# Will this change to a Trainium2 kernel pass its check?

The kernel runs 3 model parts in a row (wan, longf, mobilellm) on the 8 cores of one Trainium2 chip. It is written with Tile and Bass and kept as a source tree under src/, which a build step joins into one file. The check builds it, runs it in the instruction-level simulator with the race detector on, and compares the outputs with a reference. The source before the change passes.

## The change

~~~diff
--- a/src/common/ffn.py
+++ b/src/common/ffn.py
@@ -1,6 +1,6 @@
 from dataclasses import dataclass, field
 from typing import Callable
-from src.common.kit import BF16
+from src.common.kit import ACT, BF16
 from src.common.matmul import part
 from src.common.pipeline import by_hand
 @dataclass
@@ -12,7 +12,9 @@
     hidden: Callable
     per_bank: int
     acc: str
-    pause: bool = False
+    pair: bool = True
+    resume: bool = False
+    scale: Callable = None
 @dataclass
 class Rows:
     which: str
@@ -20,7 +22,12 @@
     sums: object
     hid: dict = field(default_factory=dict)
     ins: object = None
-def order(count):
+def order(count, pair):
+    if not pair:
+        steps = [(1, 0, 0)]
+        for i in range(1, count):
+            steps += [(1, 0, i), (0, 0, i - 1)]
+        return steps + [(0, 0, count - 1)]
     first = [(1, 0, 0), (1, 0, 1), (0, 0, 0), (1, 1, 0), (1, 1, 1), (0, 1, 0)]
     for i in range(2, count):
         first += [(1, 0, i), (1, 1, i)]
@@ -34,23 +41,22 @@
                  i == 0 and f == 0 and t % spec.per_bank == 0, i == last and f == len(spec.chunks[i]) - 1)
 def run(kit, spec, h, behind=(None, None)):
     name, stream = spec.name, kit.stream
-    kit.cross.swap(f"{name}.h_swap", [_flat_pair(kit, f"{name}.h_far", h)])
+    own, far = Rows("own", h, kit.ps(spec.acc, [128, spec.tiles, spec.n])), None
+    if spec.pair:
+        kit.cross.swap(f"{name}.h_swap", [_flat_pair(kit, f"{name}.h_far", h)])
+        far = Rows("far", kit.live[f"{name}.h_far"], kit.ps(spec.acc, [128, spec.tiles, spec.n]))
     if behind[0]:
         behind[0]()
-    own, far = (Rows(which, x, kit.ps(spec.acc, [128, spec.tiles, spec.n]))
-                for which, x in (("own", h), ("far", kit.live[f"{name}.h_far"])))
-    weights, steps = {}, order(len(spec.chunks))
-    left = {(up, i): 2 for up, _, i in steps}
+    weights, steps = {}, order(len(spec.chunks), spec.pair)
+    left = {(up, i): 1 + spec.pair for up, _, i in steps}
     with by_hand(kit):
         for up, is_far, i in steps:
             rows = far if is_far else own
-            if spec.pause and (up, is_far, i) == (1, 0, len(spec.chunks) - 1):
-                stream.pause()
             if up:
                 if not is_far:
                     weights[i] = {k: stream.take(f"{name}.{k}{i}", keep=True) for k in _keys(stream, name, i)}
                 rows.hid[i] = spec.hidden(kit, rows, i, weights[i])
-                if is_far and i == 0 and stream.paused:
+                if spec.resume and is_far and i == 0:
                     stream.resume(rows.ins)
             else:
                 _down(kit, spec, rows, weights[i]["down"], i)
@@ -63,6 +69,8 @@
                 for k in weights[i]:
                     if (k != "down") == bool(up):
                         stream.free(f"{name}.{k}{i}")
+    if not spec.pair and behind[1]:
+        behind[1]()
     return own.sums
 def _keys(stream, name, i):
     return [k for k in ("gate", "up", "down") if stream.has(f"{name}.{k}{i}")]
@@ -70,10 +78,15 @@
     return tuple(x[:].rearrange("p a b -> p (a b)") for x in (kit.live[far], own))
 def _send(kit, spec, far):
     out = kit.sb(f"{spec.name}.ff_out", [128, spec.tiles, spec.n], BF16)
-    for i, t in enumerate(range(0, spec.tiles, spec.per_bank)):
-        at = slice(t, min(t + spec.per_bank, spec.tiles))
+    scale = spec.scale(kit) if spec.scale else None
+    step = 1 if spec.scale else spec.per_bank
+    for i, t in enumerate(range(0, spec.tiles, step)):
+        at = slice(t, min(t + step, spec.tiles))
+        by = {"scale": scale[:, at]} if spec.scale else {}
         if i % 2:
-            kit.nc.scalar.copy(out=out[:, at], in_=far.sums[:, at])
+            kit.nc.scalar.activation(out=out[:, at], in_=far.sums[:, at], func=ACT.Copy, **by)
+        elif spec.scale:
+            kit.nc.vector.tensor_scalar_mul(out=out[:, at], in0=far.sums[:, at], scalar1=scale[:, at])
         else:
             kit.nc.vector.tensor_copy(out=out[:, at], in_=far.sums[:, at])
     kit.cross.swap(f"{spec.name}.ff_swap", [_flat_pair(kit, f"{spec.name}.ff_far", out)])
--- a/src/common/shards.py
+++ b/src/common/shards.py
@@ -2,8 +2,7 @@
 HALF = "hbm"
 CORES = 8
 GROUPS = 4
-FFN = {(layer, name) for layer, names in (("wan", ("w_up", "w_down", "b_up")), ("longf", ("w_up", "w_down", "b_up")),
-                                          ("mobilellm", ("w_gate", "w_up", "w_down"))) for name in names}
+FFN = {(layer, name) for layer, names in (("wan", ("w_up", "w_down", "b_up")), ("mobilellm", ("w_gate", "w_up", "w_down"))) for name in names}
 CHIP = [list(range(CORES))]
 def spec():
     by_group_cols = ("wan_w_q", "wan_w_k", "wan_w_v", "wan_w_ck", "wan_w_cv")
--- a/src/common/stream.py
+++ b/src/common/stream.py
@@ -34,10 +34,11 @@
         return [(slice(0, 128), i, kit.ins[n][:, at].rearrange("(t p) c -> p t c", p=128)) for i, n in enumerate(names)]
     return Load(key, (128, len(names), kts, 128), parts)
 class Stream:
-    def __init__(self, kit, loads, ring_bytes, lanes):
+    def __init__(self, kit, loads, ring_bytes, lanes, holds):
         self.kit, self.loads, self.ring_bytes = kit, loads, ring_bytes
         self.index = {load.key: i for i, load in enumerate(loads)}
-        self.begun, self.next, self.last, self.paused, self.gate = 0, 0, None, False, None
+        self.begun, self.next, self.last, self.gate = 0, 0, None, None
+        self.holds = [self.index[key] for key in holds] + [len(loads)]
         self.tiles, self.live, self.at = {}, {}, 0
         self.sems, self.lane = [kit.tc.alloc_semaphore(f"stream{i}") for i in range(lanes)], 0
     def has(self, key):
@@ -67,14 +68,13 @@
             done.update({(sem, n): [t] for sem, n in counts.items()})
         self.tiles[i], self.live[i], self.at = t, (lo, hi), hi
     def run_ahead(self, most=None):
-        end = len(self.loads) if most is None else self.index[most] + 1
-        while self.begun < end and not self.paused and (place := self._place(self.begun)):
+        end = self.holds[0] + 1 if most is None else self.index[most] + 1
+        while self.begun < min(end, len(self.loads)) and (place := self._place(self.begun)):
             self._start(self.begun, *place)
             self.begun += 1
-    def pause(self):
-        self.paused = True
     def resume(self, after):
-        self.paused, self.gate = False, after.ins.name
+        self.holds.pop(0)
+        self.gate = after.ins.name
         self.run_ahead()
     def take(self, key, keep=False):
         i = self.index[key]
@@ -82,7 +82,7 @@
         if self.last is not None:
             self.free(self.last)
         self.run_ahead()
-        assert i in self.tiles, f"{key} is needed while the stream pauses"
+        assert i in self.tiles, f"{key} is needed while the stream is held"
         self.next, self.last = i + 1, None if keep else key
         return self.tiles.pop(i)
     def free(self, key):
--- a/src/longf/config.py
+++ b/src/longf/config.py
@@ -4,7 +4,7 @@
 E = 64
 ROWS = 640
 TILES = ROWS // 128
-FF_HERE = 3072 // 2
+FF = 3072
 FF_CHUNK = 4
 EPS = 1e-5
 SCALE = 0.125
--- a/src/longf/ffn.py
+++ b/src/longf/ffn.py
@@ -12,13 +12,12 @@
         col = bias[:, c.FF_CHUNK * i + f:c.FF_CHUNK * i + f + 1]
         kit.live["longf.gelu"] = rows.ins = nc.scalar.activation(out=hid[:, f, :], in_=ps[:, f, :], func=ACT.Gelu_apprx_tanh, bias=col)
     return hid
-SPEC = ffn.Spec("longf", c.KT, c.N, chunks(), _hidden, c.KT, "lacc", pause=True)
+SPEC = ffn.Spec("longf", c.KT, c.N, chunks(), _hidden, c.KT, "lacc", pair=False)
 def run(kit, behind):
     nc, x1, res = kit.nc, kit.live["longf.x1"], kit.live["longf.res"]
     sums = ffn.run(kit, SPEC, x1, behind)
     norms.tables(kit, kit.live["longf.gelu"])
     nc.vector.tensor_tensor(out=res[:], in0=sums[:], in1=res[:], op=ALU.add)
-    nc.vector.tensor_tensor(out=res[:], in0=kit.live["longf.ff_far"][:], in1=res[:], op=ALU.add)
     y = kit.sb("longf.y", [128, c.KT, c.N], BF16)
     norms.layer(kit, "longf.n2", res[:], c.KT, c.N, c.EPS, kit.col["longf.g_m"], kit.col["longf.b_m"], [y])
 
--- a/src/longf/plan.py
+++ b/src/longf/plan.py
@@ -3,11 +3,11 @@
 from src.common.kit import BF16
 from src.common.stream import pair_columns, rows
 from src.longf import config as c
-COLUMNS = [("b_o", 6), ("g_a", 6), ("b_a", 6), ("b_up", 12), ("b_down", 6), ("g_m", 6), ("b_m", 6)]
+COLUMNS = [("b_o", 6), ("g_a", 6), ("b_a", 6), ("b_up", 24), ("b_down", 6), ("g_m", 6), ("b_m", 6)]
 BANKS = {"lmm": (0, 1, 2), "lqkv": (0, 1, 2, 3), "lsc": (0, 1), "ltp": (2, 3), "lmix": (4, 5, 6, 7), "lacc": (6, 7),
          "lup": (0, 1, 2, 3)}
 def chunks():
-    return [[128] * c.FF_CHUNK for _ in range(c.FF_HERE // 128 // c.FF_CHUNK)]
+    return [[128] * c.FF_CHUNK for _ in range(c.FF // 128 // c.FF_CHUNK)]
 def loads():
     out = [pair_columns("longf.qkv", ["longf_w_q", "longf_w_k", "longf_w_v"], c.KT, c.PAIRS),
            rows("longf.o", "longf_w_o", 0, c.KT, 0, c.D)]
@@ -16,21 +16,18 @@
         out.append(rows(f"longf.down{i}", "longf_w_down", c.FF_CHUNK * i, c.FF_CHUNK, 0, c.D))
     return out
 INBOX = [("longf.xs", [128, 8, c.KT, c.N], BF16, "wan.out", "longf.qkv"), ("longf.mixes", [128, 8, c.N], BF16, "wan.out", "longf.out")]
-INBOX += [(f"longf.{n}_far", [128, c.KT, c.N], BF16, "wan.out", "longf.ffn") for n in ("h", "ff")]
 STAGE = [("longf.stage", [8, c.N, c.D])]
 def buffers():
     tile = 2 * c.KT * c.N
     return [
         Buf("longf.masks", 512, "wan.out", "longf.attend"), Buf("longf.q", 4 * c.ROWS, "wan.out", "longf.attend"),
         Buf("longf.pair_bias_rows", 256, "wan.norm", "wan.out"), Buf("longf.pair_bias", 12, "wan.out", "longf.attend"),
-        Buf("longf.x_own", tile, "longf.qkv", "longf.out"),
         Buf("longf.k", 2 * c.ROWS, "longf.qkv", "longf.attend"), Buf("longf.vT", 2 * c.ROWS, "longf.qkv", "longf.qkv"),
         Buf("longf.v", 2 * c.ROWS, "longf.qkv", "longf.attend"),
         Buf("longf.small", 16, "longf.attend", "longf.attend", 4), Buf("longf.p", 768, "longf.attend", "longf.attend", 3),
         Buf("longf.pT", 768, "longf.attend", "longf.attend", 3), Buf("longf.mix", 16 * c.N, "longf.attend", "longf.ffn"),
         Buf("longf.res", 2 * tile, "longf.qkv", "longf.ffn"), Buf("longf.x1", tile, "longf.out", "longf.ffn"),
         Buf("longf.hid_own", 2 * c.FF_CHUNK * c.N, "longf.ffn", "longf.ffn", 3),
-        Buf("longf.hid_far", 2 * c.FF_CHUNK * c.N, "longf.ffn", "longf.ffn", 3), Buf("longf.ff_out", tile, "longf.ffn", "mobilellm.qkv"),
         Buf("longf.y", tile, "longf.ffn", "mobilellm.out"), Buf("longf.yrow", 2 * c.D, "longf.emit", "mobilellm.ffn"),
     ] + norms.buffers("longf.n1", c.KT, c.N, "longf.out", "longf.out") + norms.buffers("longf.n2", c.KT, c.N, "longf.ffn", "longf.ffn")
 
--- a/src/longf/qkv.py
+++ b/src/longf/qkv.py
@@ -10,10 +10,7 @@
     return column.unsqueeze(2).to_broadcast([128, column.shape[1], n])
 def gather(kit):
     nc, x = kit.nc, kit.live["longf.x"]
-    own = kit.sb("longf.x_own", [128, c.KT, c.N], BF16)
-    nc.vector.tensor_copy(out=own[:], in_=x)
-    kit.cross.gather("longf.x", [(kit.live["longf.xs"][:].rearrange("p r t i -> p r (t i)"),
-                                  own[:].rearrange("p t i -> p (t i)"))])
+    kit.cross.gather("longf.x", [(kit.live["longf.xs"][:], x)], "R p t i -> S p R t i")
     res = kit.sb("longf.res", [128, c.KT, c.N], F32)
     nc.gpsimd.tensor_tensor(out=res[:], in0=x, in1=over_rows(kit.col["longf.b_o"]), op=ALU.add)
 def _project(kit, w, which):
--- a/src/schedule.py
+++ b/src/schedule.py
@@ -30,6 +30,7 @@
 from src.mobilellm import plan as mobile_plan
 from src.mobilellm import qkv as mobile_qkv
 RING_BYTES, LANES = 8 * 12288, 4
+HOLDS = ("wan.cq2", "wan.down1", "longf.down1", "mobilellm.q2")
 LIMIT = 200 * 1024
 STAGES = ["begin", "wan.mod", "wan.norm", "wan.qkv", "wan.attend", "wan.mix", "wan.out", "wan.cross", "wan.cout",
           "wan.ffn", "longf.qkv", "wan.emit", "longf.attend", "longf.out", "longf.ffn", "mobilellm.norm", "mobilellm.qkv",
@@ -41,7 +42,7 @@
     bufs += columns.buffers("later", "wan.norm", "wan.out", "mobilellm.ffn")
     banks = wan_plan.BANKS | longf_plan.BANKS | mobile_plan.BANKS
     kit.arena = Arena(tc, STAGES, bufs, banks, RING_BYTES, LIMIT)
-    kit.stream = Stream(kit, [*wan_plan.loads(), *longf_plan.loads(), *mobile_plan.loads()], RING_BYTES, LANES)
+    kit.stream = Stream(kit, [*wan_plan.loads(), *longf_plan.loads(), *mobile_plan.loads()], RING_BYTES, LANES, HOLDS)
     kit.cross = Exchange(kit)
     kit.cross.open(wan_plan.INBOX, [], wan_plan.EXCHANGES)
     return kit
@@ -90,7 +91,7 @@
     wan_mix.run(kit)
     kit.cross.open(wan_plan.INBOX_2 + longf_plan.INBOX + mobile_plan.INBOX,
                    wan_plan.STAGE + longf_plan.STAGE + mobile_plan.STAGE,
-                   ["wan.h_swap", "wan.ff_swap", "longf.x", "wan.emit", "longf.mix", "longf.h_swap", "longf.ff_swap", "mobilellm.kv",
+                   ["wan.h_swap", "wan.ff_swap", "longf.x", "wan.emit", "longf.mix", "mobilellm.kv",
                     "longf.emit", "mobilellm.h_swap", "mobilellm.ff_swap", "mobilellm.emit"])
     wan_cross_kv.scale(kit)
     wan_out.self_attention(kit)
--- a/src/wan/ffn.py
+++ b/src/wan/ffn.py
@@ -15,7 +15,7 @@
         kit.live["wan.gelu"] = rows.ins = nc.scalar.activation(out=hid[:width, f, :], in_=ps[:width, f, :], func=ACT.Gelu_apprx_tanh, bias=col)
     assert n <= c.FF_CHUNK
     return hid
-SPEC = ffn.Spec("wan", c.KT, c.OWN, chunks(), _hidden, 4, "acc", pause=True)
+SPEC = ffn.Spec("wan", c.KT, c.OWN, chunks(), _hidden, 4, "acc", resume=True, scale=lambda kit: kit.col["wan.gate2"])
 def run(kit):
     nc, xT = kit.nc, kit.live["wan.xT"]
     h = kit.sb("wan.h2", [128, c.KT, c.OWN], BF16)
@@ -28,7 +28,6 @@
         nc.vector.scalar_tensor_tensor(out=xT[:, t, :], in0=sums[:, t, :], scalar=gate[:, t:t + 1], in1=xT[:, t, :],
                                        op0=ALU.mult, op1=ALU.add)
     y, far = kit.sb("wan.y", [128, c.KT, c.OWN], BF16), kit.live["wan.ff_far"]
-    for t in range(c.KT):
-        nc.vector.scalar_tensor_tensor(out=y[:, t, :], in0=far[:, t, :], scalar=gate[:, t:t + 1], in1=xT[:, t, :],
-                                       op0=ALU.mult, op1=ALU.add)
+    for t in (slice(0, 6), slice(6, 12)):
+        nc.vector.tensor_tensor(out=y[:, t], in0=far[:, t], in1=xT[:, t], op=ALU.add)
 
--- a/src/wan/out_proj.py
+++ b/src/wan/out_proj.py
@@ -4,21 +4,22 @@
 def _project(kit, name, pairs_of, finish):
     for g in range(3):
         w, ps = kit.stream.take(f"wan.{name}{g}"), kit.ps("mm", [128, 4, c.OWN])
-        if (name, g) == ("co", 2):
-            kit.stream.pause()
         for i in range(4):
             chain(kit.nc, ps[:, i, :], pairs_of(w, slice(128 * i, 128 * i + 128)))
         for i in range(4):
-            finish(4 * g + i, ps[:, i, :])
+            ins = finish(4 * g + i, ps[:, i, :])
+            if (name, g, i) == ("o", 0, 0):
+                kit.stream.resume(ins)
 def self_attention(kit):
     nc, mixes, xT = kit.nc, kit.live["wan.mixes"], kit.live["wan.xT"]
     gate, xb = kit.col["wan.gate1"], kit.sb("wan.xb", [128, c.KT, c.OWN], BF16)
     def pairs(w, cols):
         return [(w[:, 3 * g + j, cols], mixes[:, 2 * g:2 * g + 2, j, :]) for g in range(4) for j in range(3)]
     def finish(t, ps):
-        nc.vector.scalar_tensor_tensor(out=xT[:, t, :], in0=ps, scalar=gate[:, t:t + 1], in1=xT[:, t, :],
-                                       op0=ALU.mult, op1=ALU.add)
+        ins = nc.vector.scalar_tensor_tensor(out=xT[:, t, :], in0=ps, scalar=gate[:, t:t + 1], in1=xT[:, t, :],
+                                             op0=ALU.mult, op1=ALU.add)
         nc.scalar.copy(out=xb[:, t, :], in_=xT[:, t, :])
+        return ins
     _project(kit, "o", pairs, finish)
 def cross_attention(kit):
     nc, mix, xT, bias = kit.nc, kit.live["wan.cmix"], kit.live["wan.xT"], kit.col["wan.b_co"]
~~~

## Review

The change removes the pair exchange from the longf feed-forward, moves the wan gate into the sender, and replaces pause by a list of holds that resume moves on. It edits src/common/ffn.py most. What are the full loop, the frees and the two behind callbacks in the source before the change?

~~~text
$ cat -n src/common/ffn.py | sed -n '1,79p'
1	from dataclasses import dataclass, field
2	from typing import Callable
3	from src.common.kit import BF16
4	from src.common.matmul import part
5	from src.common.pipeline import by_hand
6	@dataclass
7	class Spec:
8	    name: str
9	    tiles: int
10	    n: int
11	    chunks: list
12	    hidden: Callable
13	    per_bank: int
14	    acc: str
15	    pause: bool = False
16	@dataclass
17	class Rows:
18	    which: str
19	    h: object
20	    sums: object
21	    hid: dict = field(default_factory=dict)
22	    ins: object = None
23	def order(count):
24	    first = [(1, 0, 0), (1, 0, 1), (0, 0, 0), (1, 1, 0), (1, 1, 1), (0, 1, 0)]
25	    for i in range(2, count):
26	        first += [(1, 0, i), (1, 1, i)]
27	        first += [(0, 0, i - 1), (0, 1, i - 1)] if i < count - 1 else [(0, 1, i - 1), (0, 1, i), (0, 0, i - 1), (0, 0, i)]
28	    return first
29	def _down(kit, spec, rows, w, i):
30	    hid, last = rows.hid.pop(i), len(spec.chunks) - 1
31	    for f, width in enumerate(spec.chunks[i]):
32	        for t in range(spec.tiles):
33	            part(kit.nc, rows.sums[:, t, :], w[:width, f, 128 * t:128 * t + 128], hid[:width, f, :],
34	                 i == 0 and f == 0 and t % spec.per_bank == 0, i == last and f == len(spec.chunks[i]) - 1)
35	def run(kit, spec, h, behind=(None, None)):
36	    name, stream = spec.name, kit.stream
37	    kit.cross.swap(f"{name}.h_swap", [_flat_pair(kit, f"{name}.h_far", h)])
38	    if behind[0]:
39	        behind[0]()
40	    own, far = (Rows(which, x, kit.ps(spec.acc, [128, spec.tiles, spec.n]))
41	                for which, x in (("own", h), ("far", kit.live[f"{name}.h_far"])))
42	    weights, steps = {}, order(len(spec.chunks))
43	    left = {(up, i): 2 for up, _, i in steps}
44	    with by_hand(kit):
45	        for up, is_far, i in steps:
46	            rows = far if is_far else own
47	            if spec.pause and (up, is_far, i) == (1, 0, len(spec.chunks) - 1):
48	                stream.pause()
49	            if up:
50	                if not is_far:
51	                    weights[i] = {k: stream.take(f"{name}.{k}{i}", keep=True) for k in _keys(stream, name, i)}
52	                rows.hid[i] = spec.hidden(kit, rows, i, weights[i])
53	                if is_far and i == 0 and stream.paused:
54	                    stream.resume(rows.ins)
55	            else:
56	                _down(kit, spec, rows, weights[i]["down"], i)
57	                if is_far and i == len(spec.chunks) - 1:
58	                    _send(kit, spec, far)
59	                    if behind[1]:
60	                        behind[1]()
61	            left[up, i] -= 1
62	            if not left[up, i]:
63	                for k in weights[i]:
64	                    if (k != "down") == bool(up):
65	                        stream.free(f"{name}.{k}{i}")
66	    return own.sums
67	def _keys(stream, name, i):
68	    return [k for k in ("gate", "up", "down") if stream.has(f"{name}.{k}{i}")]
69	def _flat_pair(kit, far, own):
70	    return tuple(x[:].rearrange("p a b -> p (a b)") for x in (kit.live[far], own))
71	def _send(kit, spec, far):
72	    out = kit.sb(f"{spec.name}.ff_out", [128, spec.tiles, spec.n], BF16)
73	    for i, t in enumerate(range(0, spec.tiles, spec.per_bank)):
74	        at = slice(t, min(t + spec.per_bank, spec.tiles))
75	        if i % 2:
76	            kit.nc.scalar.copy(out=out[:, at], in_=far.sums[:, at])
77	        else:
78	            kit.nc.vector.tensor_copy(out=out[:, at], in_=far.sums[:, at])
79	    kit.cross.swap(f"{spec.name}.ff_swap", [_flat_pair(kit, f"{spec.name}.ff_far", out)])
~~~

The lines of src/common/ffn.py showed that the run starts with a swap and frees weights after two uses each. How does gather in src/common/exchange.py lay out its data, and does it accept the third argument that the change now passes in src/longf/qkv.py?

~~~text
$ cat -n src/common/exchange.py | sed -n '1,63p'
1	from contextlib import ExitStack
2	from concourse import mybir
3	from concourse.libnrt import TRN2_NUM_CORES_PER_NODE
4	from src.common import peers
5	from src.common.arena import Buf
6	from src.common.kit import BF16, F32
7	from src.common.shards import CHIP, CORES
8	REPEAT = "R p f -> S p R f"
9	def buffers(inbox):
10	    out = []
11	    for name, shape, dtype, first, last in inbox:
12	        size = 4 if dtype == F32 else 2
13	        for n in shape[1:]:
14	            size *= n
15	        out.append(Buf(name, size, first, last))
16	    return out
17	class Exchange:
18	    def __init__(self, kit):
19	        self.kit, self.stack, self.cc, self.sems, self.sent = kit, ExitStack(), None, {}, {}
20	    def open(self, inbox, stages, names):
21	        kit = self.kit
22	        self.close()
23	        for name, shape, dtype, *_ in inbox:
24	            kit.sb(name, shape, dtype)
25	        for name, shape in stages:
26	            kit.live[name] = kit.nc.dram_tensor(name.replace(".", "_"), shape, BF16)
27	        shared = [kit.live[name][:] for name, *_ in [*inbox, *stages]]
28	        self.cc = self.stack.enter_context(kit.tc.collective(replica_groups=CHIP, shared_outs=shared, sems=len(names)))
29	        self.sems = dict(zip(names, self.cc.sems))
30	    def close(self):
31	        self.stack.close()
32	    def _arms(self, engines=(mybir.EngineType.Pool,)):
33	        for arm in self.kit.tc.SwitchCoreId(list(engines), n=TRN2_NUM_CORES_PER_NODE):
34	            yield arm, arm.logical % CORES
35	    def words(self, name, sends):
36	        cc, sem = self.cc, self.sems[name]
37	        total = sum(cc.remote_dma_broadcast_einops(out, src, remote_sem=sem, **form) for out, src, form in sends)
38	        cc.wait_inc(sem, total, acquire=[out for out, *_ in sends])
39	    def gather(self, name, pairs, pattern=REPEAT):
40	        self.words(name, [(out, src, dict(repeat=pattern)) for out, src in pairs])
41	    def scatter(self, name, pairs, pattern, **sizes):
42	        self.words(name, [(out, src, dict(rearrange=pattern, sizes=sizes)) for out, src in pairs])
43	    def swap(self, name, moves):
44	        cc, sem = self.cc, self.sems[name]
45	        for arm, rank in self._arms():
46	            to = peers.target(arm, rank ^ 1)
47	            for dst, src in moves:
48	                cc.remote_dma(dst, src, remote_sem=sem, **to)
49	        cc.wait_inc(sem, len(moves) * peers.PAIR_ENGINES, acquire=[dst for dst, _ in moves])
50	    def send_to_0(self, name, stage, rows):
51	        cc, sem, nc = self.cc, self.sems[name], self.kit.nc
52	        self.sent[name] = self.sent.get(name, 0) + 1
53	        for arm, rank in self._arms((mybir.EngineType.Pool, mybir.EngineType.SP)):
54	            if rank:
55	                cc.remote_dma(stage[rank], rows, remote_sem=sem, **peers.target(arm, 0))
56	            else:
57	                nc.sync.dma_start(out=stage[0], in_=rows)
58	    def finish_on_0(self, name, stage, store):
59	        cc, sem, sent = self.cc, self.sems[name], self.sent[name]
60	        for arm, rank in self._arms((mybir.EngineType.Pool, mybir.EngineType.SP)):
61	            if not rank:
62	                cc.wait_inc(sem, sent * sum(peers.engines(arm, r, 0) for r in range(1, CORES)), acquire=[stage[1:]])
63	                store()
~~~

Those lines showed gather takes a pattern, and the diff shows that the changed resume pops one hold. Where does src/ take, free, pause, resume or run the stream ahead, and does each of the four holds have one resume?

~~~text
$ grep -rnE 'stream\.|\.pause|\.resume|run_ahead|ffn\.Spec|ffn\.run' src
src/wan/cross_kv.py:25:            self.w = kit.stream.take("wan.ck")
src/wan/cross_kv.py:35:        w, ps = kit.stream.take("wan.cv"), kit.ps("gap", [128, 384])
src/wan/cross.py:13:            w, ps = kit.stream.take(f"wan.cq{g}"), kit.ps("mm", [128, 4, c.OWN])
src/wan/mod.py:12:    w, ps, own = kit.stream.take(f"wan.{key}"), kit.ps(group, [128, 3]), kit.sb("wan.mod_own", [128, 3], F32, turn)
src/wan/ffn.py:18:SPEC = ffn.Spec("wan", c.KT, c.OWN, chunks(), _hidden, 4, "acc", pause=True)
src/wan/ffn.py:26:    sums = ffn.run(kit, SPEC, h)
src/wan/out_proj.py:6:        w, ps = kit.stream.take(f"wan.{name}{g}"), kit.ps("mm", [128, 4, c.OWN])
src/wan/out_proj.py:8:            kit.stream.pause()
src/wan/qkv.py:10:        self.w = kit.stream.take(f"wan.{which}")
src/wan/qkv.py:73:    w = kit.stream.take("wan.v")
src/mobilellm/ffn.py:19:SPEC = ffn.Spec("mobilellm", c.KT, c.N, chunks(), _hidden, 8, "bacc")
src/mobilellm/ffn.py:25:    sums = ffn.run(kit, SPEC, h, behind)
src/mobilellm/out_proj.py:8:        w = kit.stream.take(f"mobilellm.o{j}")
src/mobilellm/attend.py:20:            self.kit.stream.resume(arrived)
src/mobilellm/qkv.py:49:    w, own = kit.stream.take("mobilellm.k"), kit.sb("mobilellm.k_own", [128, 3, c.N], BF16)
src/mobilellm/qkv.py:51:    wv, own_v = kit.stream.take("mobilellm.v"), kit.sb("mobilellm.v_own", [128, 384], BF16)
src/mobilellm/qkv.py:60:        w, wq = kit.stream.take(f"mobilellm.q{j}"), kit.sb("mobilellm.wq", [128, c.KT, c.PER, 2, c.E], BF16, j)
src/schedule.py:54:    kit.stream.run_ahead("wan.mod_in")
src/schedule.py:56:    kit.stream.run_ahead()
src/schedule.py:100:    wan_ffn.run(kit)
src/schedule.py:112:    longf_ffn.run(kit, (y0.send, y0.send))
src/schedule.py:122:    mobile_ffn.run(kit, (y1.send, y1.finish))
src/common/stream.py:40:        self.begun, self.next, self.last, self.paused, self.gate = 0, 0, None, False, None
src/common/stream.py:69:    def run_ahead(self, most=None):
src/common/stream.py:71:        while self.begun < end and not self.paused and (place := self._place(self.begun)):
src/common/stream.py:75:        self.paused = True
src/common/stream.py:77:        self.paused, self.gate = False, after.ins.name
src/common/stream.py:78:        self.run_ahead()
src/common/stream.py:84:        self.run_ahead()
src/common/stream.py:90:        self.run_ahead()
src/common/ffn.py:47:            if spec.pause and (up, is_far, i) == (1, 0, len(spec.chunks) - 1):
src/common/ffn.py:48:                stream.pause()
src/common/ffn.py:51:                    weights[i] = {k: stream.take(f"{name}.{k}{i}", keep=True) for k in _keys(stream, name, i)}
src/common/ffn.py:53:                if is_far and i == 0 and stream.paused:
src/common/ffn.py:54:                    stream.resume(rows.ins)
src/common/ffn.py:65:                        stream.free(f"{name}.{k}{i}")
src/common/ffn.py:68:    return [k for k in ("gate", "up", "down") if stream.has(f"{name}.{k}{i}")]
src/longf/ffn.py:15:SPEC = ffn.Spec("longf", c.KT, c.N, chunks(), _hidden, c.KT, "lacc", pause=True)
src/longf/ffn.py:18:    sums = ffn.run(kit, SPEC, x1, behind)
src/longf/out_proj.py:8:    w, ps = kit.stream.take("longf.o"), kit.ps("lmm", [128, c.KT, c.N])
(42 lines in all)
~~~

The diff's lines of src/schedule.py show that wan_plan supplies loads, banks and inboxes. Which loads stand between wan.o0, wan.cq2 and wan.down1, and which banks and buffers does the wan feed-forward own?

~~~text
$ cat -n src/wan/plan.py | sed -n '1,67p'
1	from src.common import columns, norms
2	from src.common.arena import Buf
3	from src.common.kit import BF16, F32
4	from src.common.stream import my_columns, rows
5	from src.wan import config as c
6	COLUMNS = [("b_q", 3), ("b_k", 3), ("g_qn", 3), ("g_kn", 3), ("b_v", 3), ("b_ck", 3), ("g_ckn", 3),
7	           ("g_cqn", 3), ("b_o", 12), ("b_cq", 12), ("b_co", 12), ("b_cv", 12), ("b_up", 18), ("b_down", 12)]
8	BANKS = {"mm": (0, 1, 2), "tr": (3, 4), "st": (5,), "xt": (0, 1, 2, 3, 4, 5), "sc": (0, 1, 2, 3),
9	         "tp": (4, 5), "mix": (6,), "gap": (7,), "acc": (2, 3, 4, 5, 6, 7), "up": (0, 1)}
10	def chunks():
11	    widths = [min(128, c.FF_HERE - at) for at in range(0, c.FF_HERE, 128)]
12	    return [widths[i:i + c.FF_CHUNK] for i in range(0, len(widths), c.FF_CHUNK)]
13	def loads():
14	    out = [my_columns("wan.mod_in", "wan_w_mod", c.KT, 0, 384)]
15	    out += [rows(f"wan.{n}", f"wan_w_{n}", 0, c.KT, 0, 384) for n in ("k", "q", "v", "ck", "cv")]
16	    out += [my_columns(f"wan.mod_rest{i}", "wan_w_mod", c.KT, 3072 * (i + 1), 384) for i in range(2)]
17	    out += [rows(f"wan.{n}{i}", f"wan_w_{n}", 0, c.KT, 512 * i, 512) for n in ("o", "cq", "co") for i in range(3)]
18	    for i, widths in enumerate(chunks()):
19	        t = c.FF_CHUNK * i
20	        out.append(rows(f"wan.up{i}", "wan_w_up", 0, c.KT, 128 * t, sum(widths)))
21	        out.append(rows(f"wan.down{i}", "wan_w_down", t, len(widths), 0, c.D, widths[-1]))
22	    return out
23	INBOX = [("wan.mod_in", [128, 8, 3], F32, "begin", "wan.norm"), ("wan.mod_rest", [128, 2, 8, 3], F32, "begin", "wan.emit"),
24	         ("wan.ck", [128, 8, 3, 128], BF16, "begin", "wan.cross"),
25	         ("wan.cv", [128, 8, 384], BF16, "begin", "wan.cross"), ("wan.ck_ssqs", [128, 4, 2, 128], F32, "begin", "wan.out"),
26	         ("wan.ssqs_k", [128, 8, 4], F32, "begin", "wan.qkv"), ("wan.ssqs_q", [128, 8, 4], F32, "begin", "wan.attend"), ("wan.kT_far", [128, 3, 512], BF16, "begin", "wan.attend"),
27	         ("wan.v_far", [128, 4, 384], BF16, "begin", "wan.attend"), ("wan.mixes", [128, 8, 3, 64], BF16, "begin", "wan.out")]
28	EXCHANGES = ["wan.mod_in", "wan.mod_rest", "wan.ckv", "wan.ssq_k", "wan.ssq_q", "wan.swap_k", "wan.swap_v", "wan.mix"]
29	STAGE = [("wan.stage", [8, c.OWN, c.D])]
30	INBOX_2 = [(f"wan.{n}_far", [128, c.KT, c.OWN], BF16, "wan.out", "wan.ffn") for n in ("h", "ff")]
31	def buffers():
32	    tile = 2 * c.KT * 128
33	    out = columns.buffers("wan", "begin", "begin", "wan.emit")
34	    out += [
35	        Buf("wan.cond", 256, "begin", "wan.mod"), Buf("wan.condT", 32, "wan.mod", "wan.attend"),
36	        Buf("wan.mod_own", 12, "wan.mod", "wan.attend", 3),
37	        Buf("wan.mod_bias_rows", 256, "begin", "wan.mod"), Buf("wan.mod_bias", 288, "wan.mod", "wan.out"),
38	        Buf("wan.mem", 3072, "wan.norm", "wan.attend"), Buf("wan.memT", tile, "wan.attend", "wan.attend"),
39	        Buf("wan.ck_own", 768, "wan.attend", "wan.mix"), Buf("wan.cv_own", 768, "wan.attend", "wan.mix"),
40	        Buf("wan.ck_sq", 256, "wan.attend", "wan.attend", 3), Buf("wan.ck_ssq", 512, "wan.attend", "wan.mix"),
41	        Buf("wan.ck_gain", 12, "wan.attend", "wan.attend"),
42	        Buf("wan.ck_rstd", 1024, "wan.mix", "wan.cross"),
43	        Buf("wan.xrow", 3072, "begin", "wan.norm", 4), Buf("wan.xhat", 3072, "wan.norm", "wan.norm", 2),
44	        Buf("wan.bn", 96, "wan.norm", "wan.norm", 4), Buf("wan.hT", 4 * tile, "wan.norm", "wan.qkv"),
45	        Buf("wan.trig_rows", 512, "begin", "wan.norm", 2), Buf("wan.trig_twice", 1024, "wan.norm", "wan.norm", 2),
46	        Buf("wan.cos", 1024, "wan.norm", "wan.qkv"), Buf("wan.sin", 1024, "wan.norm", "wan.qkv"),
47	        Buf("wan.pre", 1024, "wan.qkv", "wan.qkv", 3), Buf("wan.sq", 1024, "wan.qkv", "wan.qkv", 3),
48	        Buf("wan.rope.a", 2048, "wan.qkv", "wan.qkv", 2), Buf("wan.rope.b", 2048, "wan.qkv", "wan.qkv", 2),
49	        Buf("wan.qT", 3072, "wan.qkv", "wan.attend"), Buf("wan.kT", 3072, "wan.qkv", "wan.attend"),
50	        Buf("wan.v", 3072, "wan.qkv", "wan.attend"), Buf("wan.ssq_k", 16, "wan.qkv", "wan.attend"), Buf("wan.ssq_q", 16, "wan.qkv", "wan.attend"),
51	        Buf("wan.half", 4, "begin", "wan.attend"),
52	        Buf("wan.ssq_sum", 48, "wan.qkv", "wan.attend", 2),
53	        Buf("wan.rstd_k", 16, "wan.qkv", "wan.qkv"), Buf("wan.rstd_q", 16, "wan.attend", "wan.attend"), Buf("wan.diag", 512, "wan.qkv", "wan.qkv", 2),
54	        Buf("wan.small", 16, "wan.attend", "wan.attend", 4), Buf("wan.p", 2048, "wan.attend", "wan.attend", 3),
55	        Buf("wan.pT", 8192, "wan.attend", "wan.attend", 2), Buf("wan.mix", 3072, "wan.attend", "wan.mix"),
56	        Buf("wan.xown", 3072, "wan.norm", "wan.mix"), Buf("wan.bias_o", 48, "wan.mix", "wan.out"),
57	        Buf("wan.xT", 2 * tile, "wan.mix", "wan.emit"), Buf("wan.xb", tile, "wan.out", "wan.cross"),
58	        Buf("wan.cqT", tile, "wan.cross", "wan.cross"), Buf("wan.cq_sq", tile, "wan.cross", "wan.cross"),
59	        Buf("wan.cq_rstd", 4, "wan.cross", "wan.cross"),
60	        Buf("wan.cs.small", 16, "wan.cross", "wan.cross", 4), Buf("wan.cp", 512, "wan.cross", "wan.cross", 4),
61	        Buf("wan.cpT", 2048, "wan.cross", "wan.cross", 2), Buf("wan.cmix", tile, "wan.cross", "wan.cout"),
62	        Buf("wan.h2", tile, "wan.ffn", "wan.ffn"), Buf("wan.hid_own", 1024, "wan.ffn", "wan.ffn", 3), Buf("wan.hid_far", 1024, "wan.ffn", "wan.ffn", 3),
63	        Buf("wan.ff_out", 2 * c.KT * c.OWN, "wan.ffn", "wan.emit"),
64	        Buf("wan.bias_down", 48, "wan.ffn", "wan.ffn"),
65	        Buf("wan.y", tile, "wan.ffn", "longf.out"), Buf("wan.yrow", 3072, "wan.emit", "mobilellm.norm"),
66	    ]
67	    return out + norms.buffers("wan.n2", c.KT, c.OWN, "wan.ffn", "wan.ffn")
~~~

The same lines of src/schedule.py show that mobile_plan supplies the last loads. Which mobilellm loads follow longf.down1, and where does mobilellm.q2 stand among them?

~~~text
$ cat -n src/mobilellm/plan.py | sed -n '1,52p'
1	from src.common.arena import Buf
2	from src.common.kit import BF16
3	from src.common.stream import Load, rows
4	from src.mobilellm import config as c
5	COLUMNS = [("g_a", 9), ("g_m", 9)]
6	BANKS = {"bmm": (0, 1, 2), "bsc": (0, 1, 2, 3), "btp": (4, 5), "bmix": (6, 7), "bacc": (4, 5, 6, 7), "bup": (0, 1, 2, 3)}
7	def _out_rows(j):
8	    def parts(kit):
9	        w, n = kit.ins["mobilellm_w_o"], c.PER * c.E
10	        return [(slice(64 * b, 64 * b + 64), slice(0, c.PER),
11	                 w[(2 * j + b) * n:(2 * j + b + 1) * n, :].rearrange("(g e) c -> e g c", e=c.E)) for b in range(2)]
12	    return Load(f"mobilellm.o{j}", (128, c.PER, c.D), parts)
13	def chunks():
14	    return [[128] * c.FF_CHUNK for _ in range(c.FF_HERE // 128 // c.FF_CHUNK)]
15	def loads():
16	    out = [rows(f"mobilellm.{n}", f"mobilellm_w_{n}", 0, c.KT, 0, 384) for n in ("k", "v")]
17	    out += [rows(f"mobilellm.q{j}", "mobilellm_w_q", 0, c.KT, 384 * j, 384) for j in range(c.PAIRS)]
18	    out += [_out_rows(j) for j in range(c.PAIRS)]
19	    for i in range(len(chunks())):
20	        out += [rows(f"mobilellm.{n}{i}", f"mobilellm_w_{n}", 0, c.KT, 512 * i, 512) for n in ("gate", "up")]
21	        out.append(rows(f"mobilellm.down{i}", "mobilellm_w_down", c.FF_CHUNK * i, c.FF_CHUNK, 0, c.D))
22	    return out
23	INBOX = [("mobilellm.kT", [128, 8, 3, c.N], BF16, "wan.out", "mobilellm.attend"),
24	         ("mobilellm.v", [128, 9, 384], BF16, "wan.out", "mobilellm.attend")]
25	INBOX += [(f"mobilellm.{n}_far", [128, c.KT, c.N], BF16, "wan.out", "mobilellm.ffn") for n in ("h", "ff")]
26	STAGE = [("mobilellm.stage", [8, c.N, c.D])]
27	def buffers():
28	    tile, six = 2 * c.KT * c.N, 2 * c.HAVE * c.N
29	    return [
30	        Buf("mobilellm.kpos", 4 * c.KEYS, "wan.norm", "wan.out"), Buf("mobilellm.qpos", 4, "wan.norm", "wan.out"),
31	        Buf("mobilellm.mask", 2 * c.KEYS, "wan.out", "mobilellm.attend"),
32	        Buf("mobilellm.trig_rows", 2 * 64, "wan.norm", "wan.out", 2), Buf("mobilellm.trig_wide", 256, "wan.out", "wan.out", 2),
33	        Buf("mobilellm.cos", 2 * c.N, "wan.out", "mobilellm.qkv"), Buf("mobilellm.sin", 2 * c.N, "wan.out", "mobilellm.qkv"),
34	        Buf("mobilellm.n1.xb", six, "mobilellm.norm", "mobilellm.norm"), Buf("mobilellm.n1.rstd", 4 * c.N, "mobilellm.norm", "mobilellm.norm"),
35	        Buf("mobilellm.xs", 2 * six, "mobilellm.norm", "mobilellm.norm"), Buf("mobilellm.h", tile, "mobilellm.norm", "mobilellm.qkv"),
36	        Buf("mobilellm.pre", 2 * 3 * c.N, "mobilellm.qkv", "mobilellm.qkv", 4),
37	        Buf("mobilellm.rope.a", 4 * 3 * c.N, "mobilellm.qkv", "mobilellm.qkv", 2),
38	        Buf("mobilellm.rope.b", 4 * 3 * c.N, "mobilellm.qkv", "mobilellm.qkv", 2),
39	        Buf("mobilellm.k_own", 2 * 3 * c.N, "mobilellm.qkv", "mobilellm.out"), Buf("mobilellm.v_own", 768, "mobilellm.qkv", "mobilellm.out"),
40	        Buf("mobilellm.q", 2 * tile, "wan.out", "mobilellm.attend"), Buf("mobilellm.wq", 2 * c.KT * 384, "mobilellm.qkv", "mobilellm.qkv", 2),
41	        Buf("mobilellm.small", 16, "mobilellm.attend", "mobilellm.attend", 4),
42	        Buf("mobilellm.p", 2 * c.KEYS, "mobilellm.attend", "mobilellm.attend", 3),
43	        Buf("mobilellm.pT", 2 * c.KEYS, "mobilellm.attend", "mobilellm.attend", 3),
44	        Buf("mobilellm.mix", tile, "mobilellm.attend", "mobilellm.out"),
45	        Buf("mobilellm.x1", 2 * tile, "mobilellm.out", "mobilellm.ffn"),
46	        Buf("mobilellm.n2.xb", tile, "mobilellm.ffn", "mobilellm.ffn"), Buf("mobilellm.n2.rstd", 4 * c.N, "mobilellm.ffn", "mobilellm.ffn"),
47	        Buf("mobilellm.xs2", 2 * tile, "mobilellm.ffn", "mobilellm.ffn"), Buf("mobilellm.h2", tile, "mobilellm.ffn", "mobilellm.ffn"),
48	        Buf("mobilellm.act", 4 * 4 * c.N, "mobilellm.ffn", "mobilellm.ffn", 2),
49	        Buf("mobilellm.hid_own", 2 * 4 * c.N, "mobilellm.ffn", "mobilellm.ffn", 3),
50	        Buf("mobilellm.hid_far", 2 * 4 * c.N, "mobilellm.ffn", "mobilellm.ffn", 3), Buf("mobilellm.ff_out", tile, "mobilellm.ffn", "mobilellm.emit"),
51	        Buf("mobilellm.y", tile, "mobilellm.ffn", "mobilellm.emit"), Buf("mobilellm.yrow", 2 * c.D, "mobilellm.emit", "mobilellm.emit"),
52	    ]
~~~

The grep of the stream gave mobilellm/attend.py line 20 as a resume, but it printed 40 of 42 lines, so two lines are cut, likely of src/longf. Which lines in src/longf touch the stream, and is the hold at longf.down1 ever resumed before longf.up2 is taken?

~~~text
$ grep -rnE 'stream|resume|arrived' src/longf
src/longf/plan.py:4:from src.common.stream import pair_columns, rows
src/longf/out_proj.py:8:    w, ps = kit.stream.take("longf.o"), kit.ps("lmm", [128, c.KT, c.N])
src/longf/qkv.py:27:    nc, w, bias = kit.nc, kit.stream.take("longf.qkv"), kit.live["longf.pair_bias"]
src/longf/qkv.py:32:            arrived = nc.scalar.activation(out=k[:, at], in_=ps, func=ACT.Identity, bias=bias[:, 1:2])
src/longf/qkv.py:33:        kit.stream.resume(arrived)
~~~

The grep of the stream pointed to src/mobilellm/attend.py line 20 as a resume on something named arrived. In what class does it stand, and when does it run?

~~~text
$ cat -n src/mobilellm/attend.py | sed -n '1,36p'
1	from src.common import softmax
2	from src.common.kit import BF16
3	from src.common.matmul import chain, part
4	from src.common.pipeline import skewed
5	from src.mobilellm import config as c
6	class _Attention:
7	    def __init__(self, kit):
8	        self.kit, self.row, self.p, self.ps, self.pT = kit, {}, {}, {}, {}
9	        self.mixed = kit.sb("mobilellm.mix", [128, c.KT, c.N], BF16)
10	    def scores(self, i):
11	        kit, live = self.kit, self.kit.live
12	        s, q = kit.ps("bsc", [128, c.KEYS]), live["mobilellm.q"][:, i].rearrange("p b n -> p (b n)")
13	        part(kit.nc, s[:], kit.const["ident"][:], live["mobilellm.mask"][:], True, False)
14	        part(kit.nc, s[:], q, live["mobilellm.kT"][:, :, i // c.PER, :], False, True)
15	        self.p[i] = kit.sb("mobilellm.p", [128, c.KEYS], BF16, i)
16	        self.row[i] = softmax.Rows(kit, "mobilellm", s[:], self.p[i][:], 128, 1.0, i)
17	    def weights(self, i):
18	        arrived = self.row[i].shift()
19	        if i == 0:
20	            self.kit.stream.resume(arrived)
21	        self.row[i].exponentials()
22	    def normalize(self, i):
23	        self.row[i].normalize()
24	        self.ps[i] = softmax.turned(self.kit, "btp", self.p[i], 128, 4, 128)
25	    def evacuate(self, i):
26	        self.pT[i] = self.kit.sb("mobilellm.pT", [128, 4, 128], BF16, i)
27	        softmax.evacuate(self.kit, i, self.pT[i][:], self.ps[i][:], 2)
28	    def mix(self, i):
29	        kit, v, j = self.kit, self.kit.live["mobilellm.v"], i // c.PER
30	        out = kit.ps("bmix", [128, 128])
31	        chain(kit.nc, out[:], [(v[:, 2 * a + 1, 128 * j:128 * j + 128], self.pT[i][:, a, :]) for a in range(4)])
32	        kit.nc.scalar.copy(out=self.mixed[0:64, i], in_=out[0:64, 0:64])
33	        kit.nc.vector.tensor_copy(out=self.mixed[64:128, i], in_=out[64:128, 64:128])
34	def run(kit):
35	    a = _Attention(kit)
36	    skewed(kit, c.KT, [(0, a.scores), (1, a.weights), (2, a.normalize), (3, a.evacuate), (4, a.mix)])
~~~

The change and the printed lines gave four resumes: wan out_proj, the wan feed-forward, longf/qkv.py line 33 and mobilellm/attend.py line 20, matching four holds; the line that adds b_down in longf was not shown. Does src/common/shards.py give each core whole longf weights once longf leaves FFN?

~~~text
$ cat -n src/common/shards.py | sed -n '1,17p'
1	GROUP = ("core_a", "core_b")
2	HALF = "hbm"
3	CORES = 8
4	GROUPS = 4
5	FFN = {(layer, name) for layer, names in (("wan", ("w_up", "w_down", "b_up")), ("longf", ("w_up", "w_down", "b_up")),
6	                                          ("mobilellm", ("w_gate", "w_up", "w_down"))) for name in names}
7	CHIP = [list(range(CORES))]
8	def spec():
9	    by_group_cols = ("wan_w_q", "wan_w_k", "wan_w_v", "wan_w_ck", "wan_w_cv")
10	    by_group = ("wan_b_q", "wan_b_k", "wan_b_v", "wan_g_qn", "wan_g_kn", "wan_b_ck", "wan_g_ckn", "wan_g_cqn")
11	    out = {name: (None, GROUP) for name in by_group_cols}
12	    out |= {name: (GROUP,) for name in by_group}
13	    out |= {"wan_mem": (HALF, None), "wan_cos": (HALF, None), "wan_sin": (HALF, None)}
14	    halves = {"w_up": (None, HALF), "w_gate": (None, HALF), "w_down": (HALF, None), "b_up": (HALF,)}
15	    out |= {f"{layer}_{name}": spec for layer in ("wan", "longf", "mobilellm") for name, spec in halves.items()
16	            if (layer, name) in FFN}
17	    return out
~~~

FFN was the one sharding of longf weights. Hazards to weigh: a larger column table, a strided gather source, ring frees. For the first: does src/common/columns.py have room for 78 later columns, 60 of longf and 18 of mobilellm?

~~~text
$ cat -n src/common/columns.py | sed -n '1,34p'
1	import concourse.bass as bass
2	from src.common import loads
3	from src.common.arena import Buf
4	from src.common.kit import BF16, F32
5	def buffers(name, first, turned, last):
6	    return [Buf(f"{name}.rows", 256, first, turned), Buf(f"{name}.cols", 512, turned, last)]
7	def begin(kit, name, vectors, engine):
8	    rows, at, moves = kit.sb(f"{name}.rows", [128, 128], BF16), 0, []
9	    if any(kit.ins[source].shape[0] % 128 for _, source, _ in vectors):
10	        kit.nc.vector.memset(rows[:], 0.0)
11	    for _, source, n in vectors:
12	        vector, full = kit.ins[source], kit.ins[source].shape[0] // 128
13	        moves.append((rows[at:at + full, :], vector[:128 * full].rearrange("(t p) -> t p", p=128)))
14	        if full < n:
15	            moves.append((rows[at + full:at + n, :vector.shape[0] - 128 * full], vector[128 * full:].unsqueeze(0)))
16	        at += n
17	    loads.start(kit, engine, f"{name}.rows", rows, moves)
18	    kit.live[f"{name}.vectors"] = vectors
19	def turn(kit, name):
20	    vectors, at = kit.live[f"{name}.vectors"], 0
21	    cols = kit.sb(f"{name}.cols", [128, 128], F32)
22	    for key, _, n in vectors:
23	        kit.col[key] = cols[:, at:at + n]
24	        at += n
25	    turn_rows(kit, kit.live[f"{name}.rows"], cols, at)
26	def turn_rows(kit, rows, cols, count):
27	    ps = kit.ps("tr", [128, count], BF16)
28	    kit.nc.tensor.transpose(ps[:], rows[:count, :], kit.const["ident"][:count, :count])
29	    kit.nc.vector.tensor_copy(out=cols[:, :count], in_=ps[:])
30	def begin_pair(kit, name, sources, pairs, engine):
31	    rows, at = kit.sb(f"{name}_rows", [128, 128], BF16), bass.ds(kit.pid(engine) % pairs * 128, 128)
32	    loads.start(kit, engine, name, rows, [(rows[i:i + 1, :], kit.ins[s][at].unsqueeze(0)) for i, s in enumerate(sources)])
33	def turn_pair(kit, name, count):
34	    turn_rows(kit, kit.live[f"{name}_rows"], kit.sb(name, [128, count], F32), count)
~~~

Tables of 128 columns hold the 78, while the line that adds b_down in longf stayed unshown. The printed lines of src/mobilellm/plan.py used c.PAIRS without its value. What are the sizes in the configs, the gate2 source and the place where b_down enters res?

~~~text
$ grep -rnE '^(N|OWN|KT|D|FF[A-Z_]*|ROWS|SEGMENTS|NEXT_FIRST|PAIRS|PER|TILES|HAVE|KEYS|E)\b.*=|def by_hand|gate2|b_down|stack|priority|yield|x1\b|in_order|FF_HERE' src
src/main.py:5:def tile_stack_wan_longf_mobilellm_kernel(tc, ins, outs):
src/wan/config.py:1:D = 1536
src/wan/config.py:2:KT = D // 128
src/wan/config.py:4:ROWS = 1024
src/wan/config.py:8:FF_HERE = 4480 // 2
src/wan/config.py:9:FF_CHUNK = 4
src/wan/config.py:12:SEGMENTS = ((0, 48), (384, 16))
src/wan/config.py:14:OWN = 2 * MINE
src/wan/config.py:15:NEXT_FIRST = 48
src/wan/plan.py:7:           ("g_cqn", 3), ("b_o", 12), ("b_cq", 12), ("b_co", 12), ("b_cv", 12), ("b_up", 18), ("b_down", 12)]
src/wan/plan.py:11:    widths = [min(128, c.FF_HERE - at) for at in range(0, c.FF_HERE, 128)]
src/wan/mod.py:5:TILES = 6 * c.KT
src/wan/mod.py:44:    for i, name in enumerate(("gate1", "shift2", "gain2", "gate2")):
src/wan/ffn.py:23:    gate, extra = kit.col["wan.gate2"], kit.sb("wan.bias_down", [128, c.KT], F32)
src/wan/ffn.py:24:    nc.vector.tensor_tensor(out=extra[:], in0=kit.col["wan.b_down"], in1=gate, op=ALU.mult)
src/mobilellm/config.py:1:D = 1152
src/mobilellm/config.py:2:KT = D // 128
src/mobilellm/config.py:3:HAVE = 6
src/mobilellm/config.py:4:E = 64
src/mobilellm/config.py:5:PAIRS = 3
src/mobilellm/config.py:6:PER = 3
src/mobilellm/config.py:7:FF_HERE = 3072 // 2
src/mobilellm/config.py:8:FF_CHUNK = 4
src/mobilellm/config.py:11:SEGMENTS = ((0, 48), (384, 16))
src/mobilellm/config.py:12:N = 64
src/mobilellm/config.py:13:KEYS = 8 * N
src/mobilellm/plan.py:14:    return [[128] * c.FF_CHUNK for _ in range(c.FF_HERE // 128 // c.FF_CHUNK)]
src/mobilellm/plan.py:45:        Buf("mobilellm.x1", 2 * tile, "mobilellm.out", "mobilellm.ffn"),
src/mobilellm/ffn.py:21:    nc, x1 = kit.nc, kit.live["mobilellm.x1"]
src/mobilellm/ffn.py:23:    norms.rms(kit, "mobilellm.n2", x1[:], c.KT, c.N, c.EPS, c.D, [1] * c.KT, xs[:])
src/mobilellm/ffn.py:27:    nc.vector.tensor_tensor(out=x1[:], in0=sums[:], in1=x1[:], op=ALU.add)
src/mobilellm/ffn.py:28:    nc.vector.tensor_tensor(out=y[:], in0=kit.live["mobilellm.ff_far"][:], in1=x1[:], op=ALU.add)
src/mobilellm/out_proj.py:13:    x1 = kit.sb("mobilellm.x1", [128, c.KT, c.N], F32)
src/mobilellm/out_proj.py:14:    nc.vector.tensor_tensor(out=x1[:, :6], in0=acc[:, :6], in1=x, op=ALU.add)
src/mobilellm/out_proj.py:15:    nc.vector.tensor_tensor(out=x1[:, 6:], in0=acc[:, 6:], in1=x[:, :3], op=ALU.add)
src/NAME:1:stack_wan_longf_mobilellm
src/common/arena.py:39:        self.stack = ExitStack()
src/common/arena.py:40:        self.sbuf = self.stack.enter_context(tc.tile_pool(name="arena", bufs=1))
src/common/arena.py:41:        self.psum = self.stack.enter_context(tc.tile_pool(name="banks", bufs=1, space=bass.MemoryType.PSUM))
src/common/arena.py:44:        self.stack.close()
(65 lines in all)
~~~

The grep gave src/wan/mod.py line 44 as one place that names gate2. The sender now applies its own gate to the rows of its partner, so is gate2 the same on both cores?

~~~text
$ cat -n src/wan/mod.py | sed -n '1,45p'
1	from src.common import loads
2	from src.common.kit import ACT, ALU, BF16, F32
3	from src.common.matmul import chain
4	from src.wan import config as c
5	TILES = 6 * c.KT
6	def begin(kit):
7	    for name, source, n in (("wan.cond", kit.ins["wan_cond"][0], c.KT), ("wan.mod_bias_rows", kit.ins["wan_b_mod"], TILES)):
8	        rows = kit.sb(name, [n, 128], BF16)
9	        loads.start(kit, kit.nc.scalar, name, rows, [(rows[:], source.rearrange("(t p) -> t p", p=128))])
10	def _part(kit, key, turn, out, group):
11	    nc, cond = kit.nc, kit.live["wan.condT"]
12	    w, ps, own = kit.stream.take(f"wan.{key}"), kit.ps(group, [128, 3]), kit.sb("wan.mod_own", [128, 3], F32, turn)
13	    for j in range(3):
14	        chain(nc, ps[:, j:j + 1], [(w[:, t, 128 * j:128 * j + 128], cond[:, t:t + 1]) for t in range(c.KT)])
15	    nc.vector.tensor_copy(out=own[:], in_=ps[:])
16	    return out, own[:]
17	def first(kit):
18	    nc, ident = kit.nc, kit.const["ident"]
19	    ps = kit.ps("tr", [128, c.KT], BF16)
20	    nc.tensor.transpose(ps[:], kit.live["wan.cond"][:], ident[:c.KT, :c.KT])
21	    cond = kit.sb("wan.condT", [128, c.KT], BF16)
22	    kit.live["wan.silu"] = nc.scalar.activation(out=cond[:], in_=ps[:], func=ACT.Silu)
23	    ps, bias = kit.ps("tr", [128, TILES], BF16), kit.sb("wan.mod_bias", [128, TILES], F32)
24	    nc.tensor.transpose(ps[:], kit.live["wan.mod_bias_rows"][:TILES, :], ident[:TILES, :TILES])
25	    nc.vector.tensor_copy(out=bias[:], in_=ps[:])
26	    for i in (1, 4):
27	        at = bias[:, 12 * i:12 * i + 12]
28	        nc.vector.tensor_single_scalar(out=at, in_=at, scalar=1.0, op=ALU.add)
29	    all_ = kit.live["wan.mod_in"]
30	    kit.cross.gather("wan.mod_in", [_part(kit, "mod_in", 0, all_[:], "st")])
31	    flat = all_[:].rearrange("p r f -> p (r f)")
32	    nc.vector.tensor_tensor(out=flat, in0=flat, in1=bias[:, :24], op=ALU.add)
33	    kit.col |= {"wan.shift1": flat[:, 0:12], "wan.gain1": flat[:, 12:24]}
34	def rest(kit):
35	    all_, pairs = kit.live["wan.mod_rest"], []
36	    def step(i):
37	        pairs.append(_part(kit, f"mod_rest{i}", i + 1, all_[:, i], "gap"))
38	        if i == 1:
39	            kit.cross.gather("wan.mod_rest", pairs)
40	    return [lambda: step(0), lambda: step(1)]
41	def rest_arrived(kit):
42	    flat = kit.live["wan.mod_rest"][:].rearrange("p a r f -> p (a r f)")
43	    kit.nc.vector.tensor_tensor(out=flat, in0=flat, in1=kit.live["wan.mod_bias"][:, 24:], op=ALU.add)
44	    for i, name in enumerate(("gate1", "shift2", "gain2", "gate2")):
45	        kit.col[f"wan.{name}"] = flat[:, 12 * i:12 * i + 12]
~~~

Lines 39 to 45 of src/wan/mod.py gave gate2 as one slice of a table gathered on all eight cores. The place of b_down in longf is still open. Does any line of src/ outside the change still read longf.x_own, the longf inboxes or stream.paused?

~~~text
$ grep -rnE 'x_own|longf\.(h|ff)_far|longf\.ff_out|longf\.hid|longf\.b_down|\.paused|longf_config\.|longf\.x1|longf\.res|longf\.b_o"|wan\.y"' src
src/wan/plan.py:65:        Buf("wan.y", tile, "wan.ffn", "longf.out"), Buf("wan.yrow", 3072, "wan.emit", "mobilellm.norm"),
src/wan/ffn.py:30:    y, far = kit.sb("wan.y", [128, c.KT, c.OWN], BF16), kit.live["wan.ff_far"]
src/wan/emit.py:4:    rows = emit.turn_back(kit, "wan.yrow", kit.live["wan.y"], c.KT, c.OWN)
src/schedule.py:67:    columns.begin_pair(kit, "longf.pair_bias", ["longf_b_q", "longf_b_k", "longf_b_v"], longf_config.PAIRS, nc.gpsimd)
src/schedule.py:102:    kit.live["longf.x"] = kit.live["wan.y"][:, :longf_config.KT, wan_config.NEXT_FIRST:]
src/schedule.py:113:    kit.live["mobilellm.x"] = kit.live["longf.y"][:, :, longf_config.NEXT_FIRST:]
src/common/stream.py:40:        self.begun, self.next, self.last, self.paused, self.gate = 0, 0, None, False, None
src/common/stream.py:71:        while self.begun < end and not self.paused and (place := self._place(self.begun)):
src/common/stream.py:75:        self.paused = True
src/common/stream.py:77:        self.paused, self.gate = False, after.ins.name
src/common/ffn.py:53:                if is_far and i == 0 and stream.paused:
src/longf/plan.py:26:        Buf("longf.x_own", tile, "longf.qkv", "longf.out"),
src/longf/plan.py:31:        Buf("longf.res", 2 * tile, "longf.qkv", "longf.ffn"), Buf("longf.x1", tile, "longf.out", "longf.ffn"),
src/longf/plan.py:32:        Buf("longf.hid_own", 2 * c.FF_CHUNK * c.N, "longf.ffn", "longf.ffn", 3),
src/longf/plan.py:33:        Buf("longf.hid_far", 2 * c.FF_CHUNK * c.N, "longf.ffn", "longf.ffn", 3), Buf("longf.ff_out", tile, "longf.ffn", "mobilellm.qkv"),
src/longf/ffn.py:8:    hid, ps = kit.sb(f"longf.hid_{rows.which}", [128, c.FF_CHUNK, c.N], BF16, i), kit.ps("lup", [128, c.FF_CHUNK, c.N])
src/longf/ffn.py:17:    nc, x1, res = kit.nc, kit.live["longf.x1"], kit.live["longf.res"]
src/longf/ffn.py:21:    nc.vector.tensor_tensor(out=res[:], in0=kit.live["longf.ff_far"][:], in1=res[:], op=ALU.add)
src/longf/out_proj.py:7:    nc, mix, res = kit.nc, kit.live["longf.mixes"], kit.live["longf.res"]
src/longf/out_proj.py:12:    x1 = kit.sb("longf.x1", [128, c.KT, c.N], BF16)
src/longf/out_proj.py:14:    nc.gpsimd.tensor_tensor(out=res[:], in0=res[:], in1=over_rows(kit.col["longf.b_down"]), op=ALU.add)
src/longf/qkv.py:13:    own = kit.sb("longf.x_own", [128, c.KT, c.N], BF16)
src/longf/qkv.py:17:    res = kit.sb("longf.res", [128, c.KT, c.N], F32)
src/longf/qkv.py:18:    nc.gpsimd.tensor_tensor(out=res[:], in0=x, in1=over_rows(kit.col["longf.b_o"]), op=ALU.add)
~~~

The strided broadcast stays open. The grep showed b_down entering res whole at src/longf/out_proj.py line 14, and reads of the removed names just on lines that the change rewrites. Does the changed kernel pass in the check?

## Verdict

1. The change drops the longf pair exchange, scales the wan far half at the sender, gathers longf.x from wan.y directly and replaces pauses by four holds.
2. Holds: the resumes come in order from wan/out_proj, the wan feed-forward, longf/qkv.py line 33 and mobilellm/attend.py line 20. The holds at wan.cq2, wan.down1, longf.down1 and mobilellm.q2 (PAIRS is 3) stand each at or after the last load taken before its resume. No take is starved.
3. Longf values: shards.py leaves the weights whole, columns.py has 128 columns for 60 + 18, out_proj.py line 14 adds b_down once. The new order takes each chunk once, so a left count of 1 frees it.
4. Hidden tiles: hid_own has three copies, and down i precedes up i + 2.
5. Gate: mod.py gathers one table from every core, so gate2 of the sender equals that of the receiver. Copy with a column as scale was not confirmed.
6. Gather source: wan.y lives from wan.ffn to longf.out, to the same stage as x_own. Acceptance of its stride by the broadcast is open, weighed as likely fine.
7. The strided broadcast weighs most; the kernel likely passes.

Forecast: passes.

## The check

~~~text
tile_stack_wan_longf_mobilellm.py: 45 modules, 1701 lines
Relative error of output 0 in the simulator: 2.249e-03
Relative error of output 1 in the simulator: 4.386e-03
Relative error of output 2 in the simulator: 5.143e-03
1 passed
~~~

## What the pass rests on

The changed kernel passed, with relative errors up to 5.143e-03. The holds are its new rule for what may load before each resume, and the end of stream.py was printed only in parts. Does take fail when a load behind the hold is asked for?

~~~text
$ cat -n src/common/stream.py | sed -n '68,90p'
68	            done.update({(sem, n): [t] for sem, n in counts.items()})
69	        self.tiles[i], self.live[i], self.at = t, (lo, hi), hi
70	    def run_ahead(self, most=None):
71	        end = self.holds[0] + 1 if most is None else self.index[most] + 1
72	        while self.begun < min(end, len(self.loads)) and (place := self._place(self.begun)):
73	            self._start(self.begun, *place)
74	            self.begun += 1
75	    def resume(self, after):
76	        self.holds.pop(0)
77	        self.gate = after.ins.name
78	        self.run_ahead()
79	    def take(self, key, keep=False):
80	        i = self.index[key]
81	        assert i == self.next, (key, self.loads[self.next].key)
82	        if self.last is not None:
83	            self.free(self.last)
84	        self.run_ahead()
85	        assert i in self.tiles, f"{key} is needed while the stream is held"
86	        self.next, self.last = i + 1, None if keep else key
87	        return self.tiles.pop(i)
88	    def free(self, key):
89	        self.live.pop(self.index[key])
90	        self.run_ahead()
~~~

The lines of src/common/ffn.py showed the resume after the first far chunk, which follows the take of own chunk 1. Where do HOLDS and holds stand in the changed src/, and which lines move them on?

~~~text
$ grep -rnE 'HOLDS|holds|resume' src
src/wan/ffn.py:18:SPEC = ffn.Spec("wan", c.KT, c.OWN, chunks(), _hidden, 4, "acc", resume=True, scale=lambda kit: kit.col["wan.gate2"])
src/wan/out_proj.py:12:                kit.stream.resume(ins)
src/mobilellm/attend.py:20:            self.kit.stream.resume(arrived)
src/schedule.py:33:HOLDS = ("wan.cq2", "wan.down1", "longf.down1", "mobilellm.q2")
src/schedule.py:45:    kit.stream = Stream(kit, [*wan_plan.loads(), *longf_plan.loads(), *mobile_plan.loads()], RING_BYTES, LANES, HOLDS)
src/common/stream.py:37:    def __init__(self, kit, loads, ring_bytes, lanes, holds):
src/common/stream.py:41:        self.holds = [self.index[key] for key in holds] + [len(loads)]
src/common/stream.py:71:        end = self.holds[0] + 1 if most is None else self.index[most] + 1
src/common/stream.py:75:    def resume(self, after):
src/common/stream.py:76:        self.holds.pop(0)
src/common/ffn.py:16:    resume: bool = False
src/common/ffn.py:59:                if spec.resume and is_far and i == 0:
src/common/ffn.py:60:                    stream.resume(rows.ins)
src/longf/qkv.py:30:        kit.stream.resume(arrived)
~~~

Line 85 of stream.py asserts that a taken load has begun, and line 71 ends the loads at the first hold. The list shows one resume in ffn.py, at line 60. Does a hold one load earlier, at wan.up1, leave the wan feed-forward without wan.down1?

The hold must stand no earlier than the last load taken before its resume. The wan feed-forward takes wan.up1 and wan.down1 together for own chunk 1, before the first far chunk resumes the stream. With the hold at wan.up1, line 71 of src/common/stream.py ends the loads just before wan.down1, and the one call that would move the hold on comes after that take. The build should stop with the assertion of line 85, before Tile's scheduler or the simulator runs.

~~~diff
--- a/src/schedule.py
+++ b/src/schedule.py
@@ -30,7 +30,7 @@
 from src.mobilellm import plan as mobile_plan
 from src.mobilellm import qkv as mobile_qkv
 RING_BYTES, LANES = 8 * 12288, 4
-HOLDS = ("wan.cq2", "wan.down1", "longf.down1", "mobilellm.q2")
+HOLDS = ("wan.cq2", "wan.up1", "longf.down1", "mobilellm.q2")
 LIMIT = 200 * 1024
 STAGES = ["begin", "wan.mod", "wan.norm", "wan.qkv", "wan.attend", "wan.mix", "wan.out", "wan.cross", "wan.cout",
           "wan.ffn", "longf.qkv", "wan.emit", "longf.attend", "longf.out", "longf.ffn", "mobilellm.norm", "mobilellm.qkv",
~~~

The build should refuse the kernel with an AssertionError in take, reading that wan.down1 is needed while the stream is held. No core should run, and no outputs should be compared.

~~~text
tile_stack_wan_longf_mobilellm.py: 45 modules, 1701 lines
src/main.py:6: in tile_stack_wan_longf_mobilellm_kernel
src/schedule.py:101: in schedule__run
src/wan/ffn.py:26: in wan_ffn__run
src/common/ffn.py:57: in common_ffn__run
src/common/stream.py:85: in take
E   AssertionError: wan.down1 is needed while the stream is held
1 failed
~~~

## Why

In the changed kernel, run_ahead in src/common/stream.py, called without a key, starts loads no further than the first entry of holds, and resume drops that entry. The wan feed-forward takes wan.up1 and wan.down1 for own chunk 1 before its first far chunk calls resume, so a hold at wan.down1 lets both begin. With the hold at wan.up1 instead, the build stopped at line 85 with "wan.down1 is needed while the stream is held". That run bears out this one hold; the runs do not isolate the strided gather from wan.y, the gate2 scaling in the sender or the longf chunk order, which passed together with it.

In the source before the change and in the version that passed, each load had begun when take asked for it; in the failing run, wan.down1 had not.

Read before the verdict: src/common/ffn.py:1-79, src/common/exchange.py:1-63, src/wan/plan.py:1-67, src/mobilellm/plan.py:1-52, src/mobilellm/attend.py:1-36, src/common/shards.py:1-17, src/common/columns.py:1-34, src/wan/mod.py:1-45.
